# Will this change to a Trainium2 kernel pass its check?

The kernel runs 3 model parts in a row (whispe, codegen350, persimmon) on the 8 cores of one Trainium2 chip. It is written with Tile and Bass and kept as a source tree under src/, which a build step joins into one file. The check builds it, runs it in the instruction-level simulator with the race detector on, and compares the outputs with a reference. The source before the change passes.

## The change

~~~diff
--- a/src/codegen350/order.py
+++ b/src/codegen350/order.py
@@ -23,6 +23,8 @@
     before_out.send(K, 1)
     ffn.up(K, 1, 0)
     ffn.gelu(K, 1, 0)
+    for k in (2, 3):
+        fuse.chunk(K, k)
     K.pe.wait_ge(K.sem.rr, 4)
     K.pe.wait_ge(K.sem.ve, 2)
     scores.score_half(K, HEADS, 3, 1, 0)
--- a/src/common/scores.py
+++ b/src/common/scores.py
@@ -26,7 +26,7 @@
     q0, out = 256 * b + 128 * T, m.bank(A.score_banks[h], 2)
     K.pe.wait_ge(*(gate or (S.mx, u - 1)))
     for k0, k1 in ((0, 512), (512, A.keys)):
-        ins = K.pe.matmul(out[:, k0:k1], lhsT=m.qn[heads(h), q0 : q0 + 128], rhs=m.kn[heads(h), k0:k1], start=True, stop=True)
+        ins = K.pe.matmul(out[:, k0:k1], lhsT=m.qa[:, h, q0 : q0 + 128], rhs=m.ka[:, h, k0:k1], start=True, stop=True)
     ins.then_inc(S.sc, 1)
     K.dve.wait_ge(S.sc, u - 3)
     i = 2 * h + T
--- a/src/persimmon/loads.py
+++ b/src/persimmon/loads.py
@@ -1,7 +1,7 @@
 from src.common.kit import row
 from src.common.stream import gated
 from src.persimmon.config import DOWN
-BEHIND = {1: "r_h1", 5: "r_h2", 9: "r_h4", 29: "r_h5"}
+BEHIND = {0: "r_h1", 4: "r_h4", 29: "r_h5"}
 def loads(K):
     S, m, w = K.sem, K.mem, lambda n: K.ins["persimmon_" + n]
     wu = w("w_up").rearrange("(f j p u) n -> p (f j) u n", f=2, j=4, u=2)
--- a/src/whispe/order.py
+++ b/src/whispe/order.py
@@ -37,11 +37,13 @@
     K.pe.wait_ge(K.sem.hevv, 4)
     first_scores.part(K, 1)
     K.pe.wait_ge(K.sem.qe, 9)
+    K.pe.wait_ge(K.sem.aug, 12)
     scores.score_unit(K, HEADS, 1, 1, 0, 0, (K.sem.hev, 20))
     scores.score_unit(K, HEADS, 1, 1, 0, 1, (K.sem.mp, 3))
+    consts.warm(K, 4, 5)
     scores.maxima_row(K, HEADS, 0, 0)
     vectors.later_vectors(K)
-    K.pe.wait_ge(K.sem.aug, 12)
+    consts.warm(K, 7, 5)
 def stats(K, b):
     for i in (2 * b, 2 * b + 1):
         norm_in.stats(K, i)
@@ -108,8 +110,6 @@
         ffn.up(K, 1, m)
         if m == 0:
             quadnorm.turn(K, 2, 2)
-        if m % 2:
-            fuse.chunk(K, m // 2)
     tables.widen(K)
     ffn.down_first(K, 1)
     out.add(K, 0)
@@ -126,7 +126,7 @@
         if m == 1:
             quadnorm.turn(K, 3, 0)
         if m % 2:
-            fuse.chunk(K, 2 + m // 2)
+            fuse.chunk(K, m // 2)
     ffn.down_first(K, 2)
     out.add(K, 1)
     next_norm.read(K, 1)
~~~

## Review

The change itself touches codegen350/order.py, common/scores.py, persimmon/loads.py and whispe/order.py. Where do aug and warm sit in whispe/order.py?

~~~text
$ cat -n src/whispe/order.py | sed -n '1,80p'
1	from src.codegen350 import norm as next_norm
2	from src.codegen350 import tables
3	from src.common import consts, exchange, quadnorm, scores, softmax, vectors
4	from src.persimmon import fuse
5	from src.whispe import ffn, first_scores, norm_in, oproj, out, qkv
6	from src.whispe.config import HEADS
7	def heads(K):
8	    K.act.preload_act_table_set("exp_and_others")
9	    keep_columns = vectors.first_columns(K)
10	    consts.warm(K, 44, 6)
11	    stats(K, 0)
12	    for i in (0, 1):
13	        norm_in.normalize(K, i)
14	        norm_in.turn(K, i)
15	    keep_columns()
16	    consts.warm(K, 12, 6)
17	    stats(K, 1)
18	    norm_in.gain(K, 0)
19	    for i in (2, 3):
20	        norm_in.normalize(K, i)
21	        norm_in.turn(K, i)
22	    stats(K, 2)
23	    qkv.project(K, 0)
24	    norm_in.gain(K, 1)
25	    keep(K, 0)
26	    for i in (4, 5):
27	        norm_in.normalize(K, i)
28	        norm_in.turn(K, i)
29	    qkv.project(K, 1)
30	    norm_in.gain(K, 2)
31	    keep(K, 1)
32	    qkv.project_qk(K, 2)
33	    first_scores.part(K, 0)
34	    qkv.project_v(K, 2)
35	    keep(K, 2)
36	    exchange.hello(K)
37	    K.pe.wait_ge(K.sem.hevv, 4)
38	    first_scores.part(K, 1)
39	    K.pe.wait_ge(K.sem.qe, 9)
40	    scores.score_unit(K, HEADS, 1, 1, 0, 0, (K.sem.hev, 20))
41	    scores.score_unit(K, HEADS, 1, 1, 0, 1, (K.sem.mp, 3))
42	    scores.maxima_row(K, HEADS, 0, 0)
43	    vectors.later_vectors(K)
44	    K.pe.wait_ge(K.sem.aug, 12)
45	def stats(K, b):
46	    for i in (2 * b, 2 * b + 1):
47	        norm_in.stats(K, i)
48	def keep(K, b):
49	    for x in range(3):
50	        qkv.keep(K, b, x)
51	def rounds(K):
52	    unit = lambda r, T, h: scores.score_unit(K, HEADS, r, r, T, h)
53	    between = {
54	        0: lambda: unit(1, 1, 0),
55	        1: lambda: unit(1, 1, 1),
56	        2: lambda: unit(2, 0, 0),
57	        3: lambda: (K.pe.wait_ge(K.sem.colv, 2), scores.maxima_row(K, HEADS, 1, 1, bank=7)),
58	        5: lambda: unit(2, 0, 1),
59	        6: lambda: unit(2, 1, 0),
60	        7: lambda: unit(2, 1, 1),
61	        9: lambda: oproj.turn(K, 0),
62	        10: lambda: (scores.maxima_row(K, HEADS, 2, 2), vectors.quad_tables(K)),
63	        11: lambda: oproj.project(K, 0),
64	        15: lambda: (quadnorm.combine(K, 0), oproj.finish(K, 0)),
65	    }
66	    piece = lambda n: softmax.piece(K, HEADS, n // 6, n // 6, n % 6)
67	    values = lambda n: softmax.values(K, HEADS, n // 6, n // 6, n % 6)
68	    piece(0)
69	    piece(1)
70	    for n in range(18):
71	        first = n and n % 6 == 0
72	        if not first:
73	            values(n)
74	        if n % 6 == 5:
75	            if n == 5:
76	                exchange.wait_hello(K)
77	            oproj.deal_mix(K, n // 6)
78	        ahead = n not in (10, 11)
79	        if ahead and n < 16:
80	            piece(n + 2)
~~~

What surrounds the two fuse.chunk places in whispe/order.py from line 81 on?

~~~text
$ cat -n src/whispe/order.py | sed -n '81,141p'
81	        between.get(n, lambda: None)()
82	        if n == 11:
83	            piece(12)
84	            piece(13)
85	        if first:
86	            values(n)
87	def blocks(K):
88	    quadnorm.turn(K, 0, 0)
89	    oproj.turn(K, 1)
90	    oproj.project(K, 1)
91	    K.pe.wait_ge(K.sem.tq4, 2)
92	    for m in range(4):
93	        ffn.up(K, 0, m)
94	        if m == 0:
95	            quadnorm.combine(K, 1)
96	            oproj.finish(K, 1)
97	        if m == 2:
98	            quadnorm.turn(K, 1, 1)
99	            oproj.turn(K, 2)
100	        if m == 3:
101	            oproj.project(K, 2)
102	    ffn.down_first(K, 0)
103	    quadnorm.combine(K, 2)
104	    oproj.finish(K, 2)
105	    pieces(K, 0)
106	    deal(K, 0)
107	    for m in range(4):
108	        ffn.up(K, 1, m)
109	        if m == 0:
110	            quadnorm.turn(K, 2, 2)
111	        if m % 2:
112	            fuse.chunk(K, m // 2)
113	    tables.widen(K)
114	    ffn.down_first(K, 1)
115	    out.add(K, 0)
116	    next_norm.read(K, 0)
117	    pieces(K, 1)
118	    deal(K, 1)
119	    quadnorm.combine(K, 3)
120	    next_norm.finish(K, 0)
121	    fuse.columns(K)
122	    for m in range(4):
123	        ffn.up(K, 2, m)
124	        if m == 0:
125	            tables.turn(K)
126	        if m == 1:
127	            quadnorm.turn(K, 3, 0)
128	        if m % 2:
129	            fuse.chunk(K, 2 + m // 2)
130	    ffn.down_first(K, 2)
131	    out.add(K, 1)
132	    next_norm.read(K, 1)
133	    pieces(K, 2)
134	    quadnorm.combine(K, 4)
135	    next_norm.finish(K, 1)
136	def pieces(K, b):
137	    for n, T in ffn.PIECES:
138	        ffn.down(K, b, n, T)
139	def deal(K, b):
140	    for n in range(2):
141	        ffn.deal(K, b, n)
~~~

The lines show fuse.chunk at 112 and 129, before fuse.columns at 121 for the first pair; wait aug 12 stands at 44 after maxima_row and later_vectors. What does scores.py do with qn, qa, kn and ka?

~~~text
$ cat -n src/common/scores.py | sed -n '1,44p'
1	from src.common.kit import ALU, AX, BF, block, heads
2	def score_half(K, A, r, b, T, banks=None, after=None):
3	    S, m, banks = K.sem, K.mem, banks or A.score_banks
4	    q0 = 256 * b + 128 * T
5	    top = q0 + 128 if A.causal else A.keys
6	    out = [m.bank(banks[h], 2 if A.keys > 512 else 1) for h in range(2)]
7	    K.pe.wait_ge(S.mx, 4 * r + 2 * T if after is None else after)
8	    spans = [(k, min(top, k + 512)) for k in range(0, top, 512)]
9	    for k0, k1 in spans:
10	        for h in range(2):
11	            last = not A.causal and k1 == top
12	            ins = K.pe.matmul(out[h][:, k0:k1], lhsT=m.qn[heads(h), q0 : q0 + 128], rhs=m.kn[heads(h), k0:k1], start=True, stop=not A.causal or k1 < top)
13	            if last:
14	                ins.then_inc(S.sc, 1)
15	    if A.causal:
16	        for h in range(2):
17	            K.pe.matmul(out[h][:, q0:top], lhsT=m.ident[:], rhs=m.mask_qk[:], start=False, stop=True).then_inc(S.sc, 1)
18	    K.dve.wait_ge(S.sc, 4 * r + 2 * T - 2)
19	    width = 1024 if A.keys > 512 else 512
20	    step = (banks[1] - banks[0]) * 512 // width
21	    first = banks[0] * 512 // width
22	    both = m.psum[:].rearrange("q (x k) -> q x k", k=width)[:, first : first + step + 1 : step, 0:top]
23	    K.dve.tensor_reduce(out=m.mcol[:, r % 2, T::2], in_=both, axis=AX.X, op=ALU.max, negate=True).then_inc(S.mx, 2)
24	def score_unit(K, A, r, b, T, h, gate=None):
25	    S, m, u = K.sem, K.mem, 4 * r + 2 * T + h
26	    q0, out = 256 * b + 128 * T, m.bank(A.score_banks[h], 2)
27	    K.pe.wait_ge(*(gate or (S.mx, u - 1)))
28	    for k0, k1 in ((0, 512), (512, A.keys)):
29	        ins = K.pe.matmul(out[:, k0:k1], lhsT=m.qn[heads(h), q0 : q0 + 128], rhs=m.kn[heads(h), k0:k1], start=True, stop=True)
30	    ins.then_inc(S.sc, 1)
31	    K.dve.wait_ge(S.sc, u - 3)
32	    i = 2 * h + T
33	    K.dve.tensor_reduce(out=m.mcol[:, r % 2, i : i + 1], in_=out[:, 0 : A.keys], axis=AX.X, op=ALU.max, negate=True).then_inc(S.mx, 1)
34	def maxima_row(K, A, r, b, bank=None):
35	    S, m, n = K.sem, K.mem, A.piece0[r]
36	    out = m.bank(4 + n % 2 if bank is None else bank).bitcast(BF)[64:65, 0:512]
37	    K.pe.wait_ge(S.mx, 4 * r + 4)
38	    if n >= 2 and bank is None:
39	        K.pe.wait_ge(S.ex, n - 1)
40	    for i in range(4):
41	        ins = K.pe.transpose(out[:, 128 * i : 128 * i + 128], m.mcol[:, r % 2, i : i + 1], m.ident[:])
42	    ins.then_inc(S.mr, 1)
43	    K.act.wait_ge(S.mr, r + 1)
44	    K.act.copy(out=m.qa[64:65, :, block(b)], in_=out.rearrange("o (h q) -> o h q", h=2)).then_inc(S.mq, 1)
~~~

The diff moves fuse.chunk 0 and 1 from the loop over block 1 to that over block 2, and chunks 2 and 3 from there to codegen350/order.py. What does persimmon/fuse.py read and write, and which semaphores does each chunk use?

~~~text
$ cat -n src/persimmon/fuse.py | sed -n '1,51p'
1	from src.common.kit import ACT, ALU
2	from src.common.stream import landed
3	from src.persimmon.config import load
4	GAIN, BIAS, UP = 8, 16, 4
5	def chunk(K, c):
6	    S, m = K.sem, K.mem
7	    j, u = divmod(c, 2)
8	    K.act.wait_ge(*landed(K, load(f"wu{8 + c}")))
9	    if c >= 2:
10	        K.act.wait_ge(S.fu, c - 1)
11	    tmp = m.tmp3[:, c % 2, :]
12	    K.act.activation(out=tmp, in_=m.wu3[:, 8 + c, :], func=ACT.Copy, scale=m.colb[:, u, GAIN + 4 + j : GAIN + 5 + j]).then_inc(S.fa, 1)
13	    K.dve.wait_ge(*landed(K, load(f"wu{c}")))
14	    if c == 0:
15	        K.dve.wait_ge(S.zp, 3)
16	    K.dve.wait_ge(S.fa, c + 1)
17	    g0 = m.colb[:, u, GAIN + j : GAIN + j + 1]
18	    K.dve.scalar_tensor_tensor(out=m.w3[:, c, :], in0=m.wu3[:, c, :], scalar=g0, in1=tmp, op0=ALU.mult, op1=ALU.add).then_inc(S.fu, 1)
19	def columns(K):
20	    m = K.mem
21	    src = m.colb[:, 0:2, BIAS : BIAS + 8].rearrange("p u r -> p r u").unsqueeze(3).broadcast_to([128, 8, 2, 32])
22	    K.dve.tensor_copy(out=m.bcol[:].rearrange("p (r u) x -> p r u x", u=2), in_=src).then_inc(K.sem.bc, 1)
23	def bias_rows(K):
24	    S, m = K.sem, K.mem
25	    K.pe.wait_ge(S.bc, 1)
26	    K.pe.wait_ge(S.mq, 5)
27	    K.pe.wait_ge(S.ge, 20)
28	    for n in range(2):
29	        for s in range(4):
30	            for g in range(4):
31	                c = 4 * s + g
32	                if n == 0:
33	                    K.pe.wait_ge(*landed(K, load(f"wu{c}")))
34	                ins = K.pe.matmul(
35	                    m.bank(n)[32 * g : 32 * g + 32], lhsT=m.bcol[:, c, :], rhs=m.wu3[:, c, 512 * n : 512 * n + 512], start=s == 0, stop=s == 3
36	                )
37	        ins.then_inc(S.br, 1)
38	    for n in range(2):
39	        K.act.wait_ge(S.br, n + 1)
40	        K.act.copy(out=m.brow[:, 512 * n : 512 * n + 512], in_=m.bank(n)).then_inc(S.be, 1)
41	def bias_sum(K):
42	    S, m, out = K.sem, K.mem, K.mem.bank(7)[:, 0:8]
43	    K.pe.wait_ge(S.be, 2)
44	    for t in range(8):
45	        ins = K.pe.matmul(out[:, t : t + 1], lhsT=m.brow[:, 128 * t : 128 * t + 128], rhs=m.ones[:, 0:1], start=True, stop=True)
46	    ins.then_inc(S.bs, 1)
47	    K.dve.wait_ge(S.bs, 1)
48	    up = m.colb[:, 2:4, UP : UP + 4].rearrange("p v r -> p r v")
49	    K.dve.scalar_tensor_tensor(
50	        out=m.bup3[:].rearrange("p (r v) -> p r v", v=2), in0=out.rearrange("p (r v) -> p r v", v=2), scalar=1.0 / 32, in1=up, op0=ALU.mult, op1=ALU.add
51	    ).then_inc(S.bu, 1)
~~~

Where in codegen350/order.py do the two moved chunks stand among the PE and DVE instructions?

~~~text
$ cat -n src/codegen350/order.py | sed -n '1,80p'
1	from src.codegen350 import ffn, out, qkv
2	from src.codegen350.config import HEADS
3	from src.common import exchange, quadnorm, scores, softmax
4	from src.persimmon import fuse
5	from src.persimmon import norm as next_norm
6	from src.whispe import order as before
7	from src.whispe import out as before_out
8	def layer(K):
9	    qkv.project(K, 0, range(1))
10	    quadnorm.turn(K, 4, 1)
11	    qkv.project(K, 0, range(1, 3))
12	    qkv.take(K, 0)
13	    qkv.rotate(K, 0)
14	    qkv.turn_values(K, 0)
15	    ffn.up(K, 0, 0)
16	    ffn.gelu(K, 0, 0)
17	    K.pool.wait_ge(*quadnorm.arrived(K, 4))
18	    before.deal(K, 2)
19	    K.pe.wait_ge(K.sem.rq, 2)
20	    K.pe.wait_ge(K.sem.ve, 1)
21	    heads(K, 1)
22	    before_out.send(K, 0)
23	    before_out.send(K, 1)
24	    ffn.up(K, 1, 0)
25	    ffn.gelu(K, 1, 0)
26	    K.pe.wait_ge(K.sem.rr, 4)
27	    K.pe.wait_ge(K.sem.ve, 2)
28	    scores.score_half(K, HEADS, 3, 1, 0)
29	    ffn.up(K, 1, 1)
30	    ffn.gelu(K, 1, 1)
31	    K.act.preload_act_table_set("exp_and_others")
32	    scores.score_half(K, HEADS, 3, 1, 1)
33	    ffn.up(K, 0, 1, tiles=(0,))
34	    scores.maxima_row(K, HEADS, 3, 1)
35	    ffn.up(K, 0, 1, tiles=(1,))
36	    qkv.wait_heads(K)
37	    softmax.piece(K, HEADS, 3, 1, 0)
38	    softmax.piece(K, HEADS, 3, 1, 1)
39	    K.pe.wait_ge(K.sem.ge, 18)
40	    K.pe.wait_ge(K.sem.hs, 5)
41	    scores.score_half(K, HEADS, 4, 0, 0, banks=(0, 6))
42	    softmax.piece(K, HEADS, 3, 1, 2)
43	    softmax.values(K, HEADS, 3, 1, 0)
44	    softmax.piece(K, HEADS, 3, 1, 3)
45	    softmax.values(K, HEADS, 3, 1, 1)
46	    scores.score_half(K, HEADS, 4, 0, 1, banks=(0, 6))
47	    softmax.values(K, HEADS, 3, 1, 2)
48	    softmax.values(K, HEADS, 3, 1, 3)
49	    ffn.mixed(K, 1)
50	    scores.maxima_row(K, HEADS, 4, 0, bank=0)
51	    ffn.down_first(K, 1, range(1))
52	    ffn.turn_mix(K, 1)
53	    ffn.down_first(K, 1, range(1, 2))
54	    softmax.piece(K, HEADS, 4, 0, 0)
55	    softmax.piece(K, HEADS, 4, 0, 1)
56	    pieces(K, 1)
57	    before_out.add(K, 2)
58	    for k in (4, 5):
59	        fuse.chunk(K, k)
60	    K.pool.wait_ge(K.sem.r_p[3][1], exchange.HERE)
61	    before_out.send(K, 2)
62	    softmax.values(K, HEADS, 4, 0, 0)
63	    softmax.values(K, HEADS, 4, 0, 1)
64	    ffn.mixed(K, 0)
65	    ffn.gelu(K, 0, 1)
66	    ffn.down_first(K, 0, range(1))
67	    out.add(K, 1)
68	    next_norm.read(K)
69	    ffn.down_first(K, 0, range(1, 2))
70	    ffn.turn_mix(K, 0)
71	    quadnorm.combine(K, 5)
72	    next_norm.finish(K)
73	    for T in range(2):
74	        ffn.down(K, 0, 0, T)
75	    quadnorm.turn(K, 5, 2)
76	    for T in range(2):
77	        ffn.down(K, 0, 1, T)
78	    for k in (6, 7):
79	        fuse.chunk(K, k)
80	    K.pool.wait_ge(*quadnorm.arrived(K, 5))
~~~

The change edits BEHIND in persimmon/loads.py. What do its loads wait on, and which tile does each index of BEHIND stand for?

~~~text
$ cat -n src/persimmon/loads.py | sed -n '1,17p'
1	from src.common.kit import row
2	from src.common.stream import gated
3	from src.persimmon.config import DOWN
4	BEHIND = {1: "r_h1", 5: "r_h2", 9: "r_h4", 29: "r_h5"}
5	def loads(K):
6	    S, m, w = K.sem, K.mem, lambda n: K.ins["persimmon_" + n]
7	    wu = w("w_up").rearrange("(f j p u) n -> p (f j) u n", f=2, j=4, u=2)
8	    wd = w("w_down").rearrange("(k p) n -> p k n", p=128)
9	    out = [
10	        *[(m.wu3[:, c], wu[:, c // 2, c % 2]) for low in range(8) for c in (low, low + 8)],
11	        *[
12	            (m.wd3[:, k, cols], wd[:, k, cols], (S.fu, 8) if k < 2 else (S.q, 9) if k < 6 else (S.zp, 3))
13	            for k in DOWN for cols in (slice(0, 1024), slice(1024, 2048))
14	        ],
15	        (m.bd3[:], row(w("b_down")), (S.dn, 12)),
16	    ]
17	    return gated(K, out, BEHIND)
~~~

The change adds two consts.warm rows to whispe/order.py. Which bank and tiles does warm in common/consts.py touch, and what does its second argument mean?

~~~text
$ cat -n src/common/consts.py | sed -n '1,40p'
1	from src.common.kit import ALU, AX, BF, F32, row, rows_of
2	def units(K):
3	    nc, m = K.nc, K.mem
4	    nc.gpsimd.memset(m.ident[:], 1.0)
5	    nc.gpsimd.affine_select(out=m.ident[:], in_=m.ident[:], pattern=[[-1, 128]], compare_op=ALU.is_equal, fill=0.0, base=0, channel_multiplier=1)
6	    nc.vector.memset(m.ones[:], 1.0)
7	    nc.vector.memset(m.half[:], -0.5)
8	    nc.vector.memset(m.sel[:], 0.0)
9	    nc.vector.tensor_reduce(out=m.s16[:], in_=m.ident[:].rearrange("k (r p) -> k p r", r=8), axis=AX.X, op=ALU.add)
10	    for T in range(2):
11	        nc.vector.tensor_copy(out=m.sel[:, T, 16 * T : 16 * T + 16], in_=m.s16[:])
12	    nc.vector.tensor_reduce(out=m.s32[:], in_=m.ident[:].rearrange("k (j t) -> k t j", j=4), axis=AX.X, op=ALU.add)
13	    for j in range(4):
14	        nc.vector.tensor_scalar(out=m.quad[:, j, :], in0=m.s32[:], scalar1=0.25, scalar2=None, op0=ALU.mult)
15	def masks(K):
16	    nc, m = K.nc, K.mem
17	    for mask, sign in ((m.mask_qk, 1), (m.mask_kq, -1)):
18	        nc.gpsimd.memset(mask[:], 0.0)
19	        nc.gpsimd.affine_select(out=mask[:], in_=mask[:], pattern=[[-sign, 128]], compare_op=ALU.is_ge, fill=-(2.0**100), base=0, channel_multiplier=sign)
20	    pairs, unit = (t[:].rearrange("k (i e) -> k i e", e=2) for t in (m.swap, m.ident))
21	    nc.vector.tensor_scalar(out=pairs[:, :, 0], in0=unit[:, :, 1], scalar1=-1.0, scalar2=None, op0=ALU.mult)
22	    nc.vector.tensor_copy(out=pairs[:, :, 1], in_=unit[:, :, 0])
23	    for t, eng in ((m.ka, nc.gpsimd), (m.qa, nc.vector)):
24	        eng.memset(t[64:128].rearrange("p h t -> p (h t)").bitcast(F32), 0.0)
25	    nc.gpsimd.memset(m.ka[64:65, :, :], 1.0)
26	    nc.gpsimd.memset(m.v[:, :, :, 64:65], 1.0)
27	    for a in range(4):
28	        rows = rows_of(a)
29	        unit = m.ident[rows, 32 * a : 32 * a + 4][0:4].unsqueeze(2).broadcast_to([4, 4, 32])
30	        nc.gpsimd.tensor_copy(out=m.spread[rows][0:4].rearrange("p (j t) -> p j t", j=4), in_=unit)
31	def first_vectors(K):
32	    nc, m, w = K.nc, K.mem, lambda n: K.ins["whispe_" + n]
33	    for at, n in ((0, "g_a"), (4, "b_a")):
34	        nc.scalar.dma_start(out=m.veca[at : at + 4, :], in_=w(n).rearrange("(j c) -> j c", j=4))
35	    nc.scalar.dma_start(out=m.veca[8:9, 0:128], in_=row(w("b_q")))
36	    nc.scalar.dma_start(out=m.veca[8:9, 128:256], in_=row(w("b_k")))
37	    nc.scalar.dma_start(out=m.bv1[:], in_=row(w("b_v")))
38	def warm(K, n, bank):
39	    for _ in range(n):
40	        K.pe.matmul(K.mem.bank(bank)[:, 0:128], lhsT=K.mem.ident[:], rhs=K.mem.ident[:], start=True, stop=True)
~~~

Hazards named: loads waiting r_h4 may starve chunk 2 and 3; warm may hit live bank 5; qa and ka rows 64 up may be unset or hold maxima; the aug wait may block. What does stream.py do with BEHIND and landed?

~~~text
$ cat -n src/common/stream.py | sed -n '1,22p'
1	from src.common.exchange import HERE
2	from src.common.sems import RING
3	def stream(K, first, loads, depth=RING):
4	    ring = K.sem.ring
5	    for k, (dst, src, *gates) in enumerate(loads, first):
6	        for gate in gates:
7	            K.sp.wait_ge(*gate)
8	        if k >= RING:
9	            K.sp.wait_ge(ring[k % RING], 16 * (k // RING))
10	        if k >= depth and depth < RING:
11	            K.sp.wait_ge(ring[(k - depth) % RING], 16 * ((k - depth) // RING + 1))
12	        K.sp.dma_start(out=dst, in_=src).then_inc(ring[k % RING], 16)
13	def gated(K, loads, behind):
14	    for at, name in behind.items():
15	        loads[at] = (*loads[at], (getattr(K.sem, name), HERE))
16	    return loads
17	def landed(K, k):
18	    return K.sem.ring[k % RING], 16 * (k // RING + 1)
19	def by_chunk(ap):
20	    return ap.rearrange("(j p u) n -> p j u n", j=4, u=2)
21	def chunked(t):
22	    return t.rearrange("p (j u) n -> p j u n", u=2)
~~~

Whether loads behind r_h4 can be issued in time depends on who raises it. quadnorm.turn and combine stand around the moved chunks in whispe/order.py. Which engine waits for what in quadnorm.py, and when is each exchange round sent?

~~~text
$ cat -n src/common/quadnorm.py | sed -n '1,55p'
1	from src.common.exchange import HERE, gather
2	from src.common.kit import ALU, BF, EPS
3	DV0 = 12
4	def chain_bank(K, q):
5	    return K.mem.bank(7 if q in (0, 2) else 6)
6	def read(K, q, src):
7	    S, st, mv = K.sem, K.mem.stat[:, q, :], K.mem.mv[:, q, :]
8	    K.dve.bn_stats(out=st, in_=src).then_inc(S.dv, 1)
9	    K.dve.wait_ge(S.dv, DV0 + 4 * q + 1)
10	    K.dve.bn_aggr(out=mv, in_=st).then_inc(S.dv, 1)
11	    K.dve.wait_ge(S.dv, DV0 + 4 * q + 2)
12	    K.dve.scalar_tensor_tensor(out=mv[:, 1:2], in0=mv[:, 0:1], scalar=mv[:, 0:1], in1=mv[:, 1:2], op0=ALU.mult, op1=ALU.add).then_inc(S.cmb, 1)
13	def combine(K, q):
14	    S, m = K.sem, K.mem
15	    K.pe.wait_ge(S.cmb, q + 1)
16	    K.pe.matmul(chain_bank(K, q)[:, 256:258], lhsT=m.quad[:].rearrange("k j t -> k (j t)"), rhs=m.mv[:, q, :], start=True, stop=True).then_inc(S.cmo, 1)
17	def finish(K, q, src, gain=None, bias=None, tables=None):
18	    S, m = K.sem, K.mem
19	    mom = chain_bank(K, q)[:, 256:258]
20	    cent, out, var, rstd = m.cent[:, q % 2, :], m.hq[:, q % 2, :], m.var[:, q : q + 1], m.rstd[:, q : q + 1]
21	    K.dve.wait_ge(S.cmo, q + 1)
22	    K.dve.tensor_scalar(out=var, in0=mom[:, 0:1], scalar1=mom[:, 0:1], scalar2=mom[:, 1:2], op0=ALU.mult, op1=ALU.subtract).then_inc(S.dv, 1)
23	    K.dve.wait_ge(S.dv, DV0 + 4 * q + 3)
24	    K.dve.tensor_scalar(out=var, in0=var, scalar1=-1.0, scalar2=EPS, op0=ALU.mult, op1=ALU.add).then_inc(S.vr, 1)
25	    K.pool.wait_ge(S.vr, q + 1)
26	    K.pool.tensor_tensor(out=rstd, in0=var, in1=m.half[:], op=ALU.pow).then_inc(S.pw, 1)
27	    if gain is not None:
28	        if tables:
29	            K.dve.wait_ge(*tables)
30	        K.dve.scalar_tensor_tensor(out=cent, in0=src, scalar=mom[:, 0:1], in1=gain, op0=ALU.subtract, op1=ALU.mult).then_inc(S.dv, 1)
31	        K.dve.wait_ge(S.dv, DV0 + 4 * q + 4)
32	    K.dve.wait_ge(S.pw, q + 1)
33	    if q >= 2:
34	        K.dve.wait_ge(S.tq, q - 1)
35	    if gain is not None:
36	        K.dve.scalar_tensor_tensor(out=out, in0=cent, scalar=rstd, in1=bias, op0=ALU.mult, op1=ALU.add).then_inc(S.hq, 1)
37	    else:
38	        K.dve.tensor_scalar(out=out, in0=src, scalar1=mom[:, 0:1], scalar2=rstd, op0=ALU.subtract, op1=ALU.mult).then_inc(S.hq, 1)
39	def turn(K, q, slot):
40	    S, m = K.sem, K.mem
41	    out = chain_bank(K, q).bitcast(BF)[:, 640:896]
42	    K.pe.wait_ge(S.hq, q + 1)
43	    for u in range(2):
44	        t = K.pe.transpose(out[:, 128 * u : 128 * u + 128], m.hq[:, q % 2, u:256:2], m.ident[:])
45	    t.then_inc(S.tq, 1)
46	    K.act.wait_ge(S.tq, q + 1)
47	    K.act.copy(out=m.hT[:, q, :], in_=out).then_inc(S.hs, 1)
48	    K.pool.wait_ge(S.hs, q + 1)
49	    gather(K, m.every[:, slot], m.hT[:, q, :], S.r_h[q])
50	def gathered(K, slot, c):
51	    j, u = divmod(c, 2)
52	    at = 32 * (4 * u + j)
53	    return K.mem.every[:, slot, :, at : at + 32]
54	def arrived(K, q):
55	    return K.sem.r_h[q], HERE
~~~

The change reads qa and ka in score_unit, where qn and kn were read. How does whispe/qkv.py write qn, kn, qa and ka, and which semaphores does each write raise?

~~~text
$ cat -n src/whispe/qkv.py | sed -n '1,51p'
1	from src.common.kit import ACT, block, halves_first, heads
2	from src.common.stream import landed
3	from src.whispe.config import load
4	from src.whispe.norm_in import wait_chunk
5	def bank_qk(K, b):
6	    return K.mem.bank(4 + b % 2)
7	def bank_v(K, b):
8	    return K.mem.bank(6 + b % 2)[:, 0:256]
9	def project(K, b):
10	    project_qk(K, b)
11	    project_v(K, b)
12	def project_qk(K, b):
13	    S, m, o = K.sem, K.mem, bank_qk(K, b)
14	    if b == 2:
15	        K.pe.wait_ge(S.qe, 3)
16	    for x, (w, name) in enumerate(((m.wq1, "wq"), (m.wk1, "wk"))):
17	        K.pe.wait_ge(*landed(K, load(name)))
18	        for c in range(8):
19	            if x == 0:
20	                wait_chunk(K, b, c)
21	            ins = K.pe.matmul(o[:, 256 * x : 256 * x + 256], lhsT=w[:, c, :], rhs=m.h1[:, c, block(b)], start=c == 0, stop=c == 7)
22	        ins.then_inc(S.q, 1)
23	def project_v(K, b):
24	    S, m = K.sem, K.mem
25	    K.pe.wait_ge(*landed(K, load("wv")))
26	    if b == 1:
27	        K.pe.wait_ge(S.colv, 1)
28	    for T in range(2):
29	        out, at = bank_v(K, b)[:, 128 * T : 128 * T + 128], 256 * b + 128 * T
30	        K.pe.matmul(out, lhsT=m.ones[0:1, 0:128], rhs=m.bv1[:], start=True, stop=False)
31	        for c in range(8):
32	            ins = K.pe.matmul(out, lhsT=m.h1[:, c, at : at + 128], rhs=m.wv1[:, c, :], start=False, stop=c == 7)
33	    ins.then_inc(S.q, 1)
34	def keep(K, b, x):
35	    S, m = K.sem, K.mem
36	    K.act.wait_ge(S.q, 3 * b + max(x + 1, 2))
37	    if x == 2:
38	        K.act.copy(out=m.v[:, 2 * b : 2 * b + 2, :, 0:64], in_=bank_v(K, b).rearrange("p (T h c) -> p T h c", T=2, h=2)).then_inc(S.qe, 1)
39	        return
40	    dst, apart = ((m.qn, m.qa), (m.kn, m.ka))[x]
41	    bias = m.cola[:, 2 + x, 8:9]
42	    out = dst[:, block(b)]
43	    src = bank_qk(K, b)[:, 256 * x : 256 * x + 256]
44	    if x == 0:
45	        out, src = halves_first(out), src.rearrange("q (s T p) -> q s T p", s=8, T=2)
46	    K.act.activation(out=out, in_=src, func=ACT.Identity, bias=bias).then_inc(S.qe, 1)
47	    if b == 0:
48	        K.pool.wait_ge(S.pw1, 6)
49	    K.pool.wait_ge(S.qe, 3 * b + x + 1)
50	    for h in range(2):
51	        K.pool.tensor_copy(out=apart[0:64, h, block(b)], in_=dst[heads(h), block(b)]).then_inc(S.aug, 1)
~~~

Pool raises aug in qkv.keep, and qa rows 0 to 63 copy qn. The bank of warm is 5, and qkv.bank_qk puts block 1 there, with qe 9 awaited at line 39. Which banks and semaphores does first_scores use just before the new warm?

~~~text
$ cat -n src/whispe/first_scores.py | sed -n '1,26p'
1	from src.common.kit import ALU, AX, heads
2	BANKS = ((2, 3), (5, 7))
3	def part(K, part):
4	    S, m = K.sem, K.mem
5	    k0, k1 = ((0, 512), (512, 768))[part]
6	    K.pe.wait_ge(S.qe, (6, 8)[part])
7	    if part == 0:
8	        K.pe.wait_ge(S.hev, 16)
9	    for T in range(2):
10	        if part:
11	            K.pe.wait_ge(S.mp, T + 1)
12	        for h in range(2):
13	            ins = K.pe.matmul(
14	                m.bank(BANKS[T][h])[:, 0 : k1 - k0], lhsT=m.qn[heads(h), 128 * T : 128 * T + 128], rhs=m.kn[heads(h), k0:k1], start=True, stop=True
15	            )
16	        ins.then_inc(S.sc0, 1)
17	    for T in range(2):
18	        K.dve.wait_ge(S.sc0, 2 * part + T + 1)
19	        a, b = BANKS[T]
20	        both = m.psum[:].rearrange("q (x k) -> q x k", k=512)[:, a : b + 1 : b - a, 0 : k1 - k0]
21	        out = m.mcol[:, 0, T::2] if part else m.mpart[:, T]
22	        K.dve.tensor_reduce(out=out, in_=both, axis=AX.X, op=ALU.max, negate=True).then_inc(S.mp, 1)
23	    if part:
24	        K.dve.wait_ge(S.mp, 4)
25	        cols = m.mcol[:, 0, :].rearrange("q (h T) -> q T h", h=2)
26	        K.dve.tensor_tensor(out=cols, in0=cols, in1=m.mpart[:], op=ALU.min).then_inc(S.mx, 4)
~~~

BANKS shows first_scores part 1 putting T=1 in banks 5 and 7, read by DVE before mp 4; in the lines printed, the highest mp count that PE awaits before the first new warm on bank 5 is 3, while the wait for mx 4 comes later, in maxima_row. Left open: who else waits for wu or wd3 loads, zp or the mp count?

~~~text
$ grep -rnE 'third\.load|load\(f?"w[ud]|S\.zp|S\.mp\b|sem\.mp\b|AUG0 =|DOWN =|m\.wu3|mem\.wu3|m\.w3\b|mem\.w3\b|rb =|AUG0,?' src
src/schedule.py:26:    stream.stream(K, third.load("wu0"), third_loads.loads(K))
src/whispe/order.py:41:    scores.score_unit(K, HEADS, 1, 1, 0, 1, (K.sem.mp, 3))
src/whispe/ffn.py:9:            K.pe.wait_ge(*landed(K, load("wu0")))
src/whispe/ffn.py:10:            K.pe.wait_ge(*landed(K, load("wu1")))
src/whispe/ffn.py:24:        K.pe.wait_ge(*landed(K, load("wd0")))
src/whispe/ffn.py:32:            K.pe.wait_ge(*landed(K, load("wd1")))
src/whispe/first_scores.py:11:            K.pe.wait_ge(S.mp, T + 1)
src/whispe/first_scores.py:22:        K.dve.tensor_reduce(out=out, in_=both, axis=AX.X, op=ALU.max, negate=True).then_inc(S.mp, 1)
src/whispe/first_scores.py:24:        K.dve.wait_ge(S.mp, 4)
src/whispe/oproj.py:40:    ins.then_inc(S.zp, 1)
src/whispe/oproj.py:41:    K.dve.wait_ge(S.zp, b + 1)
src/persimmon/fuse.py:8:    K.act.wait_ge(*landed(K, load(f"wu{8 + c}")))
src/persimmon/fuse.py:12:    K.act.activation(out=tmp, in_=m.wu3[:, 8 + c, :], func=ACT.Copy, scale=m.colb[:, u, GAIN + 4 + j : GAIN + 5 + j]).then_inc(S.fa, 1)
src/persimmon/fuse.py:13:    K.dve.wait_ge(*landed(K, load(f"wu{c}")))
src/persimmon/fuse.py:15:        K.dve.wait_ge(S.zp, 3)
src/persimmon/fuse.py:18:    K.dve.scalar_tensor_tensor(out=m.w3[:, c, :], in0=m.wu3[:, c, :], scalar=g0, in1=tmp, op0=ALU.mult, op1=ALU.add).then_inc(S.fu, 1)
src/persimmon/fuse.py:33:                    K.pe.wait_ge(*landed(K, load(f"wu{c}")))
src/persimmon/fuse.py:35:                    m.bank(n)[32 * g : 32 * g + 32], lhsT=m.bcol[:, c, :], rhs=m.wu3[:, c, 512 * n : 512 * n + 512], start=s == 0, stop=s == 3
src/persimmon/config.py:5:DOWN = (2, 3, 4, 5, 6, 7, 0, 1)
src/persimmon/ffn.py:13:    ffn.up(K, TILE0 + m, m, K.mem.w3, CHUNKS, lambda c: quadnorm.gathered(K, 2, c))
src/persimmon/ffn.py:33:                K.pe.wait_ge(*landed(K, load(f"wd{k}{half}")))
src/persimmon/ffn.py:43:                K.pe.wait_ge(*landed(K, load(f"wd{k}{half}")))
src/persimmon/loads.py:10:        *[(m.wu3[:, c], wu[:, c // 2, c % 2]) for low in range(8) for c in (low, low + 8)],
src/persimmon/loads.py:12:            (m.wd3[:, k, cols], wd[:, k, cols], (S.fu, 8) if k < 2 else (S.q, 9) if k < 6 else (S.zp, 3))
src/codegen350/config.py:9:AUG0 = 12
src/codegen350/tables.py:1:from src.codegen350.config import AUG0
src/codegen350/tables.py:6:    K.pool.wait_ge(S.aug, AUG0)
src/codegen350/ffn.py:11:            K.pe.wait_ge(*landed(K, load(f"wu{j}")))
src/codegen350/qkv.py:1:from src.codegen350.config import AUG0, CHUNKS, Q0, load
src/codegen350/qkv.py:40:        K.pool.wait_ge(S.aug, AUG0 + 4)
src/codegen350/qkv.py:69:    K.pe.wait_ge(K.sem.aug, AUG0 + 8)
~~~

The grep printed mp raised at first_scores line 22 alone, with PE waits on T + 1 and 3. PE therefore has no wait for mp 4 before the first new warm; mx 4 follows it. Does the check report this overwrite of bank 5?

## Verdict

1. The change moves chunks 0 to 3, swaps qn/kn for qa/ka in score_unit, shifts load gates and adds two warms on bank 5.
2. Loads: wu2 onward waits r_h4. quadnorm.turn(K, 4, 1) at codegen350/order.py line 10 sends it, before chunks 2 and 3, so no cycle was found.
3. Chunks keep their order 0 to 7; zp 3 still precedes w3.
4. qa/ka: qkv.keep raises aug 2 x 2 x 3 = 12, awaited before score_unit. Rows 64 to 127 are zeroed in consts.py lines 23 to 25, ka row 64 is 1, and qa row 64 of a block is filled after its units. Pool waits for no later PE work there, so aug does not block.
5. Bank 5: first_scores part 1 writes T=1 scores to banks 5 and 7, columns 0 to 255. DVE reads them and raises mp 4 (lines 17 to 22). Before, PE reused bank 5 only after maxima_row's mx 4, which follows mp 4.
6. Now warm(K, 4, 5) writes columns 0 to 127 of bank 5 before maxima_row. PE holds qe 9, aug 12, hev 20 and mp 3; of part 1's two reads, mp 3 covers the T=0 one and not the T=1 one. Nothing orders the DVE read with this write, so a race is likely reported. The second warm follows mx 4 and is safe.

Forecast: data race.

## The check

~~~text
tile_stack_whispe_codegen350_persimmon.py: 40 modules, 1480 lines
E   concourse.bass_interp.WorkerRaceCondition: Worker process crashed during simulation: 1 (exit code 1), 2 (exit code 1), 3 (exit code 1), 4 (exit code 1), 5 (exit code 1), 6 (exit code 1), 7 (exit code 1), 8 (exit code 1)
E   Worker 1 raised bass_rust.PsumBankConflict: PSUM bank conflict (core 0): DVE READ(banks) and the earlier PE WRITE(banks) both use PSUM bank 5, partitions 0-31, and nothing orders them: the earlier instruction is PE instruction #225 and engine DVE is only synchronized with PE instructions through #218. Two engines may not access one 2048-byte PSUM bank within the same 32-partition quadrant at the same time, reads included and whether or not their bytes overlap (here partitions 0-127 on PE and 0-127 on DVE): the bank is one single-ported RAM per partition and the hardware does not arbitrate. On trn2 the NEFF runs to completion and NRT reports TRAINIUM_NC_ERROR_TYPE_PSUM_COLLISION (NRT_EXEC_COMPLETED_WITH_ERR, code 1004), a colliding read can return corrupted data and a colliding Activation or DVE write is mostly dropped; measured for every pairing of a PE write, an Activation read or write and a DVE read or write in one block, clean across quadrants and across banks. Order the two with a semaphore wait, or put them on different banks. (neuron-cc's scheduler fences such pairs, in a 
E   Prior Instruction I-810 :  PE Matmult out=[dt.float32@banks_set+2560:[[4096, 128], [1, 128]]] in=[dt.bfloat16@timed_kernel/ident_122_set:[[128, 128], [1, 128]], dt.bfloat16@timed_kernel/ident_122_set:[[128, 128], [1, 128]]] start_tensor_calc=True stop_tensor_calc=True tile_size=(128, 128) tile_position=(0, 0)  layer=timed_kernel
E   Current Instruction I-793 : DVE TensorReduce wait:S[sc0]>=4 out=[dt.bfloat16@timed_kernel/mcol_152_set+1:[[8, 128], [2, 2]]] in=[dt.float32@banks_set+2560:[[4096, 128], [1024, 2], [1, 256]]] op=AluOpType.max axis=AxisListType.X negate=True  update:S[mp]++1 layer=timed_kernel
E   Prior WRITE AP: PhysicalAccessPattern(ap=[[4096, 128], [1, 128]], offset=2560, dtype=dt.float32, dynamic_ap_info=None, memref='banks', memsetref='banks_set', shape_register=None, bass_ap=None)
E   Current READ AP: PhysicalAccessPattern(ap=[[4096, 128], [1024, 2], [1, 256]], offset=2560, dtype=dt.float32, dynamic_ap_info=None, memref='banks', memsetref='banks_set', shape_register=None, bass_ap=None)
E   Prior Instruction Traceback:
E     File "test_sim_stack_whispe_codegen350_persimmon.py", line 1161, in test_tile_stack_whispe_codegen350_persimmon
E       _rtest()
E     File "test_sim_stack_whispe_codegen350_persimmon.py", line 867, in test_tile_stack_whispe_codegen350_persimmon
E       _ret = tile_stack_whispe_codegen350_persimmon_kernel(tc, ins, outs)
E     File "src/main.py:24, in tile_stack_whispe_codegen350_persimmon_kernel
E       schedule__layers(K)
E     File "src/schedule.py:45, in schedule__layers
E       whispe_order__heads(K)
E     File "src/whispe/order.py:43, in whispe_order__heads
E       common_consts__warm(K, 4, 5)
E     File "src/common/consts.py:40, in common_consts__warm
E       K.pe.matmul(K.mem.bank(bank)[:, 0:128], lhsT=K.mem.ident[:], rhs=K.mem.ident[:], start=True, stop=True)
E   Current Instruction Traceback:
E     File "test_sim_stack_whispe_codegen350_persimmon.py", line 1161, in test_tile_stack_whispe_codegen350_persimmon
E       _rtest()
E     File "test_sim_stack_whispe_codegen350_persimmon.py", line 867, in test_tile_stack_whispe_codegen350_persimmon
E       _ret = tile_stack_whispe_codegen350_persimmon_kernel(tc, ins, outs)
E     File "src/main.py:24, in tile_stack_whispe_codegen350_persimmon_kernel
E       schedule__layers(K)
E     File "src/schedule.py:45, in schedule__layers
E       whispe_order__heads(K)
E     File "src/whispe/order.py:38, in whispe_order__heads
E       whispe_first_scores__part(K, 1)
E     File "src/whispe/first_scores.py:22, in whispe_first_scores__part
E       K.dve.tensor_reduce(out=out, in_=both, axis=common_kit__AX.X, op=common_kit__ALU.max, negate=True).then_inc(S.mp, 1)
E   (The other workers' errors are in this exception's `raised`, and on stderr.)
1 failed
~~~

## Finding the cause

The check reported the bank 5 conflict: the warm write at whispe/order.py line 43 and the DVE read at first_scores.py line 22 are unordered. Bank 4 was last read by keep for block 2, whose qe 9 PE awaits at line 39. Does warming bank 4 let the changed kernel pass?

The message names a PE warm matmul writing bank 5 (whispe/order.py line 43) and the DVE maximum of first_scores.py line 22, waiting sc0 4 and reading banks 5 and 7. That read raises mp 4. Before line 43 PE waits for qe 9, aug 12, hev 20 and mp 3, and of part 1's two reads mp 3 covers the T=0 one, of banks 2 and 3, but not the T=1 one. The wait for mx 4, which DVE raises after mp 4, comes later in maxima_row. The added line consts.warm(K, 4, 5) set it off. Bank 4 is free there: qkv.bank_qk places blocks 0 and 2 in it, the last ACT read of it raises qe to 8, which the wait for qe 9 covers, and maxima_row next writes it from PE itself. The second warm follows mx 4 and may stay on bank 5.

~~~diff
--- a/src/whispe/order.py
+++ b/src/whispe/order.py
@@ -40,7 +40,7 @@
     K.pe.wait_ge(K.sem.aug, 12)
     scores.score_unit(K, HEADS, 1, 1, 0, 0, (K.sem.hev, 20))
     scores.score_unit(K, HEADS, 1, 1, 0, 1, (K.sem.mp, 3))
-    consts.warm(K, 4, 5)
+    consts.warm(K, 4, 4)
     scores.maxima_row(K, HEADS, 0, 0)
     vectors.later_vectors(K)
     consts.warm(K, 7, 5)
~~~

The conflict on bank 5 should be gone, since the four warm matmuls then write bank 4, whose ACT reads are ordered by qe 9 and whose next writer is PE. The moved chunks and load gates showed no open hazard in the lines read, so the kernel likely passes.

~~~text
tile_stack_whispe_codegen350_persimmon.py: 40 modules, 1480 lines
Relative error of output 0 in the simulator: 3.332e-03
Relative error of output 1 in the simulator: 4.743e-03
Relative error of output 2 in the simulator: 5.691e-03
1 passed
~~~

## Why

The added consts.warm(K, 4, 5) in whispe/order.py makes PE write bank 5 with no order against a DVE read of it. In first_scores.py, part 1 places the T=1 scores in banks 5 and 7; DVE reduces them after sc0 4 and raises mp to 4. Ahead of the warm, PE waits for mp 3, reached with part 1's T=0 read; the wait for mx 4, which follows mp 4, comes later, in maxima_row. The first run ended in PsumBankConflict, naming these two instructions. With that one warm moved to bank 4 and the rest of the change kept, the check passed. In these runs, a PE write to bank 5 placed between part 1's T=1 scores and the mx 4 wait failed, while PE writes to that bank placed after the wait held.

Read before the verdict: src/whispe/order.py:1-80, src/whispe/order.py:81-141, src/common/scores.py:1-44, src/persimmon/fuse.py:1-51, src/codegen350/order.py:1-80, src/persimmon/loads.py:1-17, src/common/consts.py:1-40, src/common/stream.py:1-22, src/common/quadnorm.py:1-55, src/whispe/qkv.py:1-51, src/whispe/first_scores.py:1-26.
